# Will this change to a Trainium2 kernel pass its check?

The kernel runs 3 model parts in a row (wan, longf, mobilellm) on the 8 cores of one Trainium2 chip. It is written with Tile and Bass and kept as a source tree under src/, which a build step joins into one file. The check builds it, runs it in the instruction-level simulator with the race detector on, and compares the outputs with a reference. The source before the change passes.

## The change

~~~diff
--- a/src/common/attend.py
+++ b/src/common/attend.py
@@ -7,7 +7,7 @@
 def columns_of(k):
     return k.shape[1] if len(k.shape) == 2 else k.shape[1] * k.shape[2]
 class Attend:
-    def __init__(self, kit, s, units, wide, out_bank, heat=(), refill=(0, None), banks=(0, 1, 2), step=None):
+    def __init__(self, kit, s, units, wide, out_bank, heat=(), refill=(None, None), banks=(0, 1, 2), step=None):
         self.banks, self.step = banks, step or (lambda n, place: None)
         self.back = 2 if wide else len(banks)
         self.refill = refill
--- a/src/longf/attend.py
+++ b/src/longf/attend.py
@@ -28,7 +28,7 @@
             kit.nc.scalar.preload_act_table_set(EXP_SET)
             parts = Parts(kit, s)
             parts.begin()
-            pipe = Attend(kit, s, [unit(kit, s, parts, n) for n in range(2 * C.TILES)], False, lambda n: 5 + n // 2 % 2, banks=(0, 1), step=parts.step)
+            pipe = Attend(kit, s, [unit(kit, s, parts, n) for n in range(2 * C.TILES)], False, lambda n: 5 + n // 2 % 2, [(2, 0)] * 5 + [(2, 1)] * 8, banks=(0, 1), step=parts.step)
             pipe.run()
             parts.finish()
             pipe.finish(sb["l_q"], sb["l_k"], sb["l_v"], sb["upper"], sb["lower"])
--- a/src/mobilellm/attend.py
+++ b/src/mobilellm/attend.py
@@ -33,7 +33,7 @@
         with section(kit, "mobilellm attention") as s:
             tiles = Tiles(kit, s)
             tiles.begin()
-            pipe = Attend(kit, s, [unit(kit, s, tiles, n) for n in range(12)], False, lambda n: place(n)[2], [(2, 2)] * 3 + [(2, 1)] * 12, (0, "m_send0"), (0, 1), tiles.step)
+            pipe = Attend(kit, s, [unit(kit, s, tiles, n) for n in range(12)], False, lambda n: place(n)[2], [(2, 2)] * 3 + [(2, 1)] * 12, banks=(0, 1), step=tiles.step)
             pipe.run()
             tiles.finish()
             pipe.finish(sb["m_qk"], sb["m_raw"], sb["lower"])
--- a/src/mobilellm/project.py
+++ b/src/mobilellm/project.py
@@ -68,6 +68,7 @@
         for i in range(4):
             self.copy(i)
         self.residual()
+        self.s.refill(upto="m_send0")
         self.sums(0)
         self.columns()
         for i in range(1, 4):
@@ -87,8 +88,6 @@
             self.add(n // 2 + 1)
         if n in (0, 2, 4) and place == "last":
             self.turn(n // 2 + 1)
-        if n == 6 and place == "last":
-            self.s.sp.after(self.s.pe)
     def finish(self):
         s, sb, ps = self.s, self.kit.sb, self.kit.ps
         s.finish(s.dve, sb["m_rstd"], sb["m_ra"], sb["m_rb"], sb["m_rot"], sb["m_cos2"], sb["m_sin2"], sb["m_yt"], sb["m_xt"], sb["m_raw"])
~~~

## Review

The diff changes the default of refill in Attend, adds heat to the longf attention and moves a refill call into mobilellm/project.py. This look opens src/common/attend.py, the first file of the diff: where are refill, heat and banks used, and on which engines?

~~~text
$ cat -n src/common/attend.py | sed -n '1,80p'
1	from src.common.base import ACT, ALU, AX
2	from src.common.warm import warm
3	class Unit:
4	    def __init__(self, q, keys, values, out, store, masks=(), ready=None):
5	        self.q, self.keys, self.values, self.out, self.store, self.masks, self.ready = q, keys, values, out, store, masks, ready
6	        self.width = 128 * len(values)
7	def columns_of(k):
8	    return k.shape[1] if len(k.shape) == 2 else k.shape[1] * k.shape[2]
9	class Attend:
10	    def __init__(self, kit, s, units, wide, out_bank, heat=(), refill=(0, None), banks=(0, 1, 2), step=None):
11	        self.banks, self.step = banks, step or (lambda n, place: None)
12	        self.back = 2 if wide else len(banks)
13	        self.refill = refill
14	        self.kit, self.s, self.units, self.wide, self.out_bank, self.heat = kit, s, units, wide, out_bank, heat
15	        self.probs, self.turns = (kit.sb[name + "_wide" * wide] for name in ("prob", "prob_t"))
16	        self.scored, self.topped, self.exped, self.ready, self.turned, self.emptied, self.mixed = ({} for _ in range(7))
17	        self.freed = {}
18	    def scores_at(self, n):
19	        return self.kit.pair(n % 2) if self.wide else self.kit.bank(self.banks[n % self.back])
20	    def turned_at(self, n):
21	        return self.kit.pair(2) if self.wide else self.kit.bank(3 + n % 2)
22	    def scores(self, n):
23	        pe, u = self.s.pe, self.units[n]
24	        if u.ready:
25	            pe.after(*u.ready())
26	        if n >= self.back:
27	            pe.after(self.s.act, self.exped[n - self.back])
28	        p, at = self.scores_at(n), 0
29	        for k in u.keys:
30	            width = columns_of(k)
31	            masks = [(b, m) for b, m in u.masks if at <= 128 * b < at + width]
32	            last = pe.engine.matmul(p[:, at:at + width], lhsT=u.q, rhs=k, start=True, stop=not masks)
33	            for j, (b, m) in enumerate(masks):
34	                last = pe.engine.matmul(p[:, 128 * b:128 * b + 128], lhsT=self.kit.sb["ident"][:], rhs=self.kit.sb[m][:], start=False, stop=j == len(masks) - 1)
35	            at += width
36	        self.scored[n] = pe.did(last)
37	    def column(self, n, j):
38	        return self.kit.sb["att_stat"][:, 4 * (n % 4) + j:4 * (n % 4) + j + 1]
39	    def top(self, n):
40	        dve, u = self.s.dve, self.units[n]
41	        dve.after(self.s.pe, self.scored[n])
42	        if n >= 4:
43	            dve.after(self.s.act, self.exped[n - 4])
44	        self.topped[n] = dve.did(dve.engine.tensor_reduce(out=self.column(n, 0), in_=self.scores_at(n)[:, 0:u.width], axis=AX.X, op=ALU.max, negate=True))
45	    def exp(self, n):
46	        act, u = self.s.act, self.units[n]
47	        act.after(self.s.dve, self.topped[n])
48	        if n >= 3:
49	            act.after(self.s.pe, self.turned[n - 3])
50	        if n >= 4:
51	            act.after(self.s.dve, self.ready[n - 4])
52	        self.exped[n] = act.did(act.engine.activation(self.prob(n), self.scores_at(n)[:, 0:u.width], ACT.Exp, bias=self.column(n, 0), accum_out=self.column(n, 1)))
53	    def prob(self, n):
54	        return self.probs[:, n % 3, 0:self.units[n].width]
55	    def diagonal(self, n):
56	        dve = self.s.dve
57	        dve.after(self.s.act, self.exped[n])
58	        if n >= 3:
59	            dve.after(self.s.pe, self.turned[n - 3])
60	        dve.did(dve.engine.reciprocal(out=self.column(n, 2), in_=self.column(n, 1)))
61	        dve.after(dve)
62	        diag = self.kit.sb["diag"][:, n % 3, :]
63	        self.ready[n] = dve.did(dve.engine.tensor_scalar(out=diag, in0=self.kit.sb["ident"][:], scalar1=self.column(n, 2), scalar2=None, op0=ALU.mult))
64	    def turn(self, n):
65	        pe, act, dve, u = self.s.pe, self.s.act, self.s.dve, self.units[n]
66	        pe.after(dve, self.ready[n])
67	        back = 1 if self.wide else 2
68	        if n >= back:
69	            for line, count in self.emptied[n - back]:
70	                pe.after(line, count)
71	        t, prob, ends = self.turned_at(n), self.prob(n), {}
72	        for b in range(u.width // 128):
73	            last = pe.engine.matmul(t[:, b * 128:(b + 1) * 128], lhsT=prob[:, b * 128:(b + 1) * 128], rhs=self.kit.sb["diag"][:, n % 3, :], start=True, stop=True)
74	            if b == 3:
75	                ends[512] = pe.did(last)
76	        ends[u.width] = self.turned[n] = ends.get(u.width) or pe.did(last)
77	        out = self.turns[:, n % 3, 0:u.width]
78	        split = [(act, 0, 512), (dve, 512, 1024)] if self.wide and n % 3 == 1 else [(act, 0, u.width)]
79	        self.emptied[n] = []
80	        for line, lo, hi in split:
~~~

Scores use kit.bank(0,1) for longf and mobilellm (line 19), turned banks 3 and 4 (line 21); dve and act read the scores (lines 44 and 52), and line 78 gives the turned banks to act alone when wide is False; lines 1 to 80 do not show the use of refill and heat. This look reads on in the same file: when does the loop call s.refill, and what does a None first element do?

~~~text
$ cat -n src/common/attend.py | sed -n '80,140p'
80	        for line, lo, hi in split:
81	            if n >= 3:
82	                line.after(pe, self.mixed[n - 3])
83	            line.after(pe, ends[hi])
84	            copy = line.engine.activation(out[:, lo:hi], t[:, lo:hi], ACT.Copy) if line is act else line.engine.tensor_copy(out[:, lo:hi], t[:, lo:hi])
85	            self.emptied[n].append((line, line.did(copy)))
86	    def mix(self, n):
87	        pe, u = self.s.pe, self.units[n]
88	        bank = self.out_bank(n)
89	        if bank in self.freed:
90	            pe.after(self.s.dve, self.freed[bank])
91	        for line, count in self.emptied[n]:
92	            pe.after(line, count)
93	        blocks = len(u.values)
94	        for b, v in enumerate(u.values):
95	            rhs = self.turns[:, n % 3, b * 128:(b + 1) * 128]
96	            last = pe.engine.matmul(u.out, lhsT=v, rhs=rhs, start=b == 0, stop=b == blocks - 1)
97	        self.mixed[n] = pe.did(last)
98	        if u.store:
99	            self.s.dve.after(pe, self.mixed[n])
100	            self.freed[bank] = u.store(self.s.dve)
101	    def run(self):
102	        last = len(self.units) - 1
103	        for n in range(last + 4):
104	            for m in ([n] if self.back == 2 else [0, 1] if n == 0 else [n + 1]):
105	                if m <= last:
106	                    self.scores(m)
107	            if n == self.refill[0]:
108	                self.s.refill(self.s.pe, self.scored[n], self.refill[1])
109	            if n < len(self.heat):
110	                warm(self.kit, self.s, *self.heat[n])
111	            if 0 <= n - 1 <= last:
112	                self.exp(n - 1)
113	            if 0 <= n - 2 <= last:
114	                self.diagonal(n - 2)
115	            if n <= last:
116	                self.top(n)
117	            self.step(n, "middle")
118	            if 0 <= n - 2 <= last:
119	                self.turn(n - 2)
120	            if 0 <= n - 3 <= last:
121	                self.mix(n - 3)
122	            self.step(n, "last")
123	    def finish(self, *read):
124	        kit, s = self.kit, self.s
125	        s.finish(s.dve, kit.sb["att_stat"], kit.sb["diag"], *kit.ps, kit.sb["ident"], self.turns)
126	        s.finish(s.act, self.probs, self.turns, *kit.ps)
127	        s.finish(s.pe, self.probs, kit.sb["ident"], self.turns, *[kit.sb["heat"]] * bool(self.heat), *read)
~~~

Lines 107 and 108 show that a None first element skips s.refill, and lines 109 and 110 show that heat calls warm at each step n below the length of the heat list; hence every user on the default loses its refill. This look follows refill, warm, heat and Attend through src: which sections use the default, and where do refill and warm lie?

~~~text
$ grep -rnE 'refill|Attend\(|warm\(|heat|m_send0' src
src/wan/norm.py:34:            warm(kit, s, 2, 8)
src/wan/norm.py:47:            s.finish(s.pe, sb["heat"], kit.ps[1])
src/wan/norm.py:74:        warm(kit, s, 4, 14)
src/wan/norm.py:78:        s.refill(dve, ready, "w_o5")
src/wan/norm.py:85:        s.finish(pe, sb["x_half0"], sb["x_half1"], sb["ident"], sb["halves"], sb["mod_a_rows"], sb["heat"], kit.ps[2])
src/wan/cross.py:85:        warm(kit, s, 2, 6)
src/wan/cross.py:95:        warm(kit, s, 7, 3)
src/wan/cross.py:99:        warm(kit, s, 7, 3)
src/wan/cross.py:104:        s.finish(s.pe, sb["memkv_all"], sb["p2"], sb["p2_t"], sb["heat"], *(sb[f"q2_t{c}"] for c in range(3)))
src/wan/output.py:12:        s.refill(pe, ends[0])
src/wan/cross_output.py:15:            warm(kit, s, 6, 8)
src/wan/cross_output.py:47:            s.finish(pe, *(sb[f"cmix{c}"] for c in range(3)), sb["brow"], sb["ones_sq"], sb["x2_h"], sb["ident"], sb["heat"])
src/wan/up.py:36:                s.refill(pe, n)
src/wan/attention.py:28:            warm(kit, s, 6, 4)
src/wan/attention.py:29:            pipe = Attend(kit, s, [unit(kit, s, n) for n in range(C.HEADS * C.TILES)], True, lambda n: 6 + n % 2, HEAT, REFILL)
src/mobilellm/output.py:24:            warm(kit, s, 0, 4)
src/mobilellm/output.py:49:            s.finish(pe, sb["m_mix_a_all"], sb["m_mix_b_all"], sb["m_yo"], sb["m_x1"], sb["m_sq"], sb["m_xg"], sb["ident"], sb["ident_f"], sb["ones_sq"], sb["heat"], *kit.ps)
src/mobilellm/project.py:67:        warm(self.kit, self.s, 5, 17)
src/mobilellm/up.py:23:        s.refill(*ready[C.BLOCKS])
src/mobilellm/attend.py:36:            pipe = Attend(kit, s, [unit(kit, s, tiles, n) for n in range(12)], False, lambda n: place(n)[2], [(2, 2)] * 3 + [(2, 1)] * 12, (0, "m_send0"), (0, 1), tiles.step)
src/common/warm.py:1:def warm(kit, s, bank, count):
src/common/warm.py:3:        kit.nc.tensor.matmul(kit.bank(bank), lhsT=kit.sb["ident"][:], rhs=kit.sb["heat"][:], start=True, stop=True)
src/common/lines.py:38:            self.refill()
src/common/lines.py:39:    def refill(self, line=None, n=None, upto=None):
src/common/consts.py:6:    ("eps6", [128, 1], F32), ("eps5", [128, 1], F32), ("pick", [72, 9], F32), ("halves", [96, 24], F32), ("heat", [128, 512], BF), ("lower", [128, 128], BF), ("upper", [128, 128], BF),
src/common/consts.py:28:        fills = (("heat", 0.5), ("ident", 1.0), ("ident_f", 1.0), ("lower", 0.0), ("upper", 0.0), ("ones_sq", 1.0), ("eps6", 1e-6), ("eps5", 1e-5))
src/common/consts.py:37:        for name in ("ones_sq", "heat", "eps6", "eps5"):
src/common/attend.py:10:    def __init__(self, kit, s, units, wide, out_bank, heat=(), refill=(0, None), banks=(0, 1, 2), step=None):
src/common/attend.py:13:        self.refill = refill
src/common/attend.py:14:        self.kit, self.s, self.units, self.wide, self.out_bank, self.heat = kit, s, units, wide, out_bank, heat
src/common/attend.py:107:            if n == self.refill[0]:
src/common/attend.py:108:                self.s.refill(self.s.pe, self.scored[n], self.refill[1])
src/common/attend.py:109:            if n < len(self.heat):
src/common/attend.py:110:                warm(self.kit, self.s, *self.heat[n])
src/common/attend.py:127:        s.finish(s.pe, self.probs, kit.sb["ident"], self.turns, *[kit.sb["heat"]] * bool(self.heat), *read)
src/longf/down.py:29:        warm(kit, s, 3, 9)
src/longf/down.py:32:        warm(kit, s, 3, 10)
src/longf/down.py:49:        s.finish(pe, sb["l_hid"], sb["ident"], sb["ones_sq"], sb["l_brow"], sb["l_xn"], sb["l_stat"], sb["ident_f"], sb["heat"], kit.ps[1])
src/longf/output.py:22:        s.refill(upto="m_up2")
src/longf/output.py:23:        warm(kit, s, 3, 5)
(44 lines in all)
~~~

The list shows wan/attention.py:29 passing its own REFILL, so among the Attend calls with visible constructors the longf section loses a default refill; longf's call spells no refill word. This look opens src/common/lines.py, named by the grep at 38 and 39: what does refill do with line, n and upto?

~~~text
$ cat -n src/common/lines.py | sed -n '1,80p'
1	from contextlib import contextmanager
2	class Line:
3	    def __init__(self, engine, sem):
4	        self.engine, self.sem, self.n = engine, sem, 0
5	    def did(self, inst, by=1):
6	        inst.then_inc(self.sem, by)
7	        self.n += by
8	        return self.n
9	    def after(self, line, n=None):
10	        self.engine.wait_ge(line.sem, line.n if n is None else n)
11	class Section:
12	    def __init__(self, kit):
13	        nc, sem = kit.nc, kit.sems
14	        self.kit, self.done, self.loaded, self.read, self.groups = kit, {}, {}, {}, {}
15	        self.pe, self.dve, self.act = Line(nc.tensor, sem["pe"]), Line(nc.vector, sem["dve"]), Line(nc.scalar, sem["act"])
16	        self.pool, self.sp = Line(nc.gpsimd, sem["pool"]), Line(nc.sync, sem["sp"])
17	    def finish(self, line, *tensors, n=None):
18	        self.done.setdefault((line.sem, line.n if n is None else n), []).extend(t[:] for t in tensors)
19	    def load(self, group, tensor, parts, engine=None, reads=()):
20	        engine = engine or self.kit.nc.sync
21	        sem = self.kit.sems[group]
22	        entry = self.groups.setdefault(group, [sem, 0, []])
23	        for dst, src in parts:
24	            engine.dma_start(out=dst, in_=src).then_inc(sem, 16)
25	            entry[1] += 16
26	        entry[2] += [tensor, *reads]
27	    def weights(self, name, line=None):
28	        stream = self.kit.stream
29	        slot = stream.slot(name)
30	        if slot in self.loaded:
31	            (line or self.pe).engine.wait_ge(stream.sems[slot], self.loaded[slot])
32	        return stream.get(name)
33	    def drop(self, name, line=None, n=None, hold=False):
34	        stream, line = self.kit.stream, line or self.pe
35	        self.read[stream.slot(name)] = (line, line.n if n is None else n)
36	        stream.release(name)
37	        if not hold:
38	            self.refill()
39	    def refill(self, line=None, n=None, upto=None):
40	        stream = self.kit.stream
41	        if line:
42	            self.sp.after(line, n)
43	        while (slot := stream.free(upto)) is not None:
44	            if slot in self.read:
45	                self.sp.after(*self.read[slot])
46	            self.loaded[slot] = stream.issue(self.loaded.get(slot, 0))
47	    def prefetch(self, count):
48	        stream = self.kit.stream
49	        for _ in range(count):
50	            slot = stream.free(None)
51	            self.loaded[slot] = stream.issue()
52	    def keep(self, *names):
53	        stream = self.kit.stream
54	        for name in names:
55	            self.read[stream.slot(name)] = (self.pe, self.pe.n)
56	    def close(self):
57	        stream = self.kit.stream
58	        for slot, (line, n) in self.read.items():
59	            if slot not in self.loaded:
60	                self.finish(line, stream.slots[slot], n=n)
61	        for line in (self.pe, self.dve, self.act, self.pool, self.sp):
62	            if line.n:
63	                self.done.setdefault((line.sem, line.n), [])
64	        for sem, n, tensors in self.groups.values():
65	            self.done.setdefault((sem, n), []).extend(t[:] for t in tensors)
66	        for slot, n in self.loaded.items():
67	            self.done.setdefault((stream.sems[slot], n), []).append(stream.slots[slot][:])
68	@contextmanager
69	def section(kit, name):
70	    s = Section(kit)
71	    with kit.tc.tile_critical(name=name, done=s.done):
72	        yield s
73	        s.close()
~~~

Lines 41 and 42 make SP wait for the line handed in, and lines 44 and 45 wait on what this section recorded in read for the slot. This look opens src/mobilellm/project.py, changed by the diff: what do begin and step do, and which SP instructions follow the removed wait at n equal 6?

~~~text
$ cat -n src/mobilellm/project.py | sed -n '36,101p'
36	        for half in range(2):
37	            to, frm = slice(32 * half, 32 * half + 32), slice(32 - 32 * half, 64 - 32 * half)
38	            sin = sb["m_sin2"][:, i, to].unsqueeze(1).to_broadcast([128, 4, 32])
39	            dve.did(nc.vector.tensor_tensor(out=b[:, :, to], in0=x[:, :, frm], in1=sin, op=ALU.mult))
40	    def add(self, i):
41	        nc, sb, dve = self.kit.nc, self.kit.sb, self.s.dve
42	        a, b = (sb[name][:, i % 2, :].rearrange("p (h e) -> p h e", h=4) for name in ("m_ra", "m_rb"))
43	        rot, twice = sb["m_rot"][:, i, :, :], lambda v: v[:, 3:4, :].to_broadcast([128, 2, 64])
44	        dve.after(dve)
45	        dve.did(nc.vector.tensor_tensor(out=rot[:, 0:2, :], in0=a[:, 0:2, :], in1=b[:, 0:2, :], op=ALU.add))
46	        dve.did(nc.vector.tensor_tensor(out=rot[:, 2:4, :], in0=twice(a), in1=twice(b), op=ALU.add))
47	        self.added[i] = dve.did(nc.vector.tensor_tensor(out=rot[:, 4:6, :], in0=a[:, 2:4, :], in1=b[:, 2:4, :], op=ALU.add))
48	    def turn(self, i):
49	        kit, pe, act = self.kit, self.s.pe, self.s.act
50	        pe.after(self.s.dve, self.added[i])
51	        if i:
52	            pe.after(act, self.stored[i - 1])
53	        p, flat = kit.bank16(7)[:, 0:384], kit.sb["m_rot"][:, i, :, :].rearrange("p h e -> p (h e)")
54	        for j in range(3):
55	            last = kit.nc.tensor.transpose(p[:, 128 * j:128 * j + 128], flat[:, 128 * j:128 * j + 128], kit.sb["ident"][:])
56	        act.after(pe, pe.did(last))
57	        self.stored[i] = act.did(kit.nc.scalar.activation(kit.sb["m_qk"][:, i, :, :], p.rearrange("p (a b) -> p a b", a=3), ACT.Copy))
58	    def residual(self):
59	        s, sb, pid = self.s, self.kit.sb, self.kit.pid_sp
60	        half = pid % 2
61	        for i in (1, 3):
62	            s.sp.after(*self.copied[i])
63	        parts = [(sb["m_yo"][:, lo:hi, :], sb["m_xt"][:, ds(at, hi - lo), ds(pid // 2 * 128, 128)]) for lo, hi, at in ((0, 2, half * 4), (2, 5, half * -2 + 2))]
64	        s.load("load_j", sb["m_yo"], parts, reads=[sb["m_xt"]])
65	    def begin(self):
66	        self.kit.nc.scalar.preload_act_table_set(EXP_SET)
67	        warm(self.kit, self.s, 5, 17)
68	        for i in range(4):
69	            self.copy(i)
70	        self.residual()
71	        self.sums(0)
72	        self.columns()
73	        for i in range(1, 4):
74	            self.sums(i)
75	        for i in range(3):
76	            self.empty(i)
77	        self.rotate(0)
78	        self.add(0)
79	        self.turn(0)
80	        self.empty(3)
81	        self.rotate(1)
82	        self.add(1)
83	    def step(self, n, place):
84	        if n in (1, 3) and place == "middle":
85	            self.rotate((n + 3) // 2)
86	        if n in (2, 4) and place == "middle":
87	            self.add(n // 2 + 1)
88	        if n in (0, 2, 4) and place == "last":
89	            self.turn(n // 2 + 1)
90	        if n == 6 and place == "last":
91	            self.s.sp.after(self.s.pe)
92	    def finish(self):
93	        s, sb, ps = self.s, self.kit.sb, self.kit.ps
94	        s.finish(s.dve, sb["m_rstd"], sb["m_ra"], sb["m_rb"], sb["m_rot"], sb["m_cos2"], sb["m_sin2"], sb["m_yt"], sb["m_xt"], sb["m_raw"])
95	        s.finish(s.act, sb["m_raw"], sb["m_yt"], sb["m_xt"], sb["m_rstd"], sb["m_qk"])
96	        s.finish(s.pe, sb["m_r_all"], sb["ident_f"], sb["m_xt"], sb["m_wqkv"], sb["m_rot"])
~~~

In this file SP waits at line 62 on copied 1 and 3; lines 90 and 91 show the wait that the change deletes, with no DMA after it in lines 92 to 96. The added longf heat targets bank 2, and parts.step from the diff runs in longf/project.py: which banks does it use, and when?

~~~text
$ cat -n src/longf/project.py | sed -n '1,66p'
1	from src.common.base import ACT
2	from src.longf import config as C
3	PARTS = ((0, 384), (384, 640))
4	def pieces(x, f, lo, hi):
5	    if lo == 0:
6	        yield 0, 128, x[:, :, f, C.MAIN:C.OWN]
7	        lo = 128
8	    yield lo, hi - lo, x[:, (lo - 128) // C.MAIN:(hi - 128) // C.MAIN, f, 0:C.MAIN]
9	class Parts:
10	    def __init__(self, kit, s):
11	        self.kit, self.s, self.w = kit, s, s.weights("l_qkv")
12	        self.emptied, self.copied, self.free = {}, {}, {}
13	    def copy(self, i):
14	        kit, dve = self.kit, self.s.dve
15	        src = C.slots(kit.sb["l_x"][:], i)
16	        out = kit.sb["l_xt"][:, :, 128 * i:128 * i + 128].rearrange("p f (r u) -> p r f u", r=src.shape[1])
17	        self.copied[i] = dve.did(kit.nc.vector.tensor_copy(out, src))
18	    def features(self, name, part, bank):
19	        kit, pe, act, a = self.kit, self.s.pe, self.s.act, int(name == "l_q")
20	        (lo, hi), p = PARTS[part], kit.bank(bank)
21	        for f in range(C.KT):
22	            for at, n, x in pieces(kit.sb["l_x"], f, lo, hi):
23	                last = kit.nc.tensor.matmul(p[:, at - lo:at - lo + n], lhsT=self.w[:, f, 1 - a, :], rhs=x, start=f == 0 and at == lo, stop=f == C.KT - 1, skip_group_check=True)
24	        act.after(pe, pe.did(last))
25	        bias = kit.sb["l_bq"][:] if a else kit.sb["l_vecs"][:, 1:2]
26	        out = kit.sb[name][:, lo:hi]
27	        n = act.did(kit.nc.scalar.activation(out, p[:, 0:hi - lo], ACT.Identity, scale=C.SCALE if a else 1.0, bias=bias))
28	        self.emptied[name, part] = self.free[bank] = (act, n)
29	    def values(self, i, bank):
30	        kit, pe, dve = self.kit, self.s.pe, self.s.dve
31	        p = kit.bank(bank)[:, 0:128]
32	        if bank in self.free:
33	            pe.after(*self.free[bank])
34	        pe.after(dve, self.copied[i])
35	        kit.nc.tensor.matmul(p, lhsT=kit.sb["ones_sq"][64:65, :], rhs=kit.sb["l_brow"][64:65, 0:128], start=True, stop=False)
36	        for f in range(C.KT):
37	            last = kit.nc.tensor.matmul(p, lhsT=kit.sb["l_xt"][:, f, 128 * i:128 * i + 128], rhs=self.w[:, f, 2, :], start=False, stop=f == C.KT - 1)
38	        dve.after(pe, pe.did(last))
39	        self.free[bank] = self.valued = (dve, dve.did(kit.nc.vector.tensor_copy(kit.sb["l_v"][:, i, :], p)))
40	    def begin(self):
41	        for i in range(2):
42	            self.copy(i)
43	        self.features("l_k", 0, 0)
44	        self.s.refill(self.s.pe)
45	        self.features("l_q", 0, 1)
46	        for i in range(2, C.TILES):
47	            self.copy(i)
48	        self.values(0, 2)
49	        self.values(1, 7)
50	        self.s.pe.after(*self.free[2])
51	    def step(self, n, place):
52	        if place != "last" or n > 4:
53	            return
54	        if n < 2:
55	            bank = (2, 7)[n]
56	            self.s.pe.after(*self.free[bank])
57	            self.features(("l_k", "l_q")[n], 1, bank)
58	        else:
59	            self.values(n, (2, 7, 2)[n - 2])
60	    def finish(self):
61	        s, sb = self.s, self.kit.sb
62	        s.keep("l_qkv")
63	        s.finish(s.dve, sb["l_v"], sb["l_xt"])
64	        s.finish(s.pe, sb["l_x"], sb["l_xt"], sb["ones_sq"], sb["l_brow"])
65	        s.finish(s.act, sb["l_k"], sb["l_q"], sb["l_vecs"], sb["l_bq"])
~~~

Line 59 gives values(4, 2) at n equal 4, its DVE copy out of bank 2 at line 39, and no PE wait after it here; lines 50 and 56 cover only earlier uses. Heat at n equal 5 writes bank 2, and warm itself is not read yet. This look opens the longf call in src/longf/attend.py: what do unit and ready hand to scores(5)?

~~~text
$ cat -n src/longf/attend.py | sed -n '1,45p'
1	from src.common.attend import Attend, Unit
2	from src.common.base import EXP_SET
3	from src.common.exchange import scatter
4	from src.common.lines import section
5	from src.common.rows import OWN, pad
6	from src.longf import config as C
7	from src.longf.project import Parts
8	def unit(kit, s, parts, n):
9	    sb, (i, h) = kit.sb, divmod(n, 2)
10	    lo, hi = max(0, i - 1), min(C.TILES - 1, i + 1)
11	    part, tile = slice(64 * h, 64 * h + 64), slice(128 * i, 128 * i + 128)
12	    o = kit.bank(5 + i % 2)
13	    masks = [(0, "upper")] * (i > 0) + [(hi - lo, "lower")] * (i < C.TILES - 1)
14	    def store(dve):
15	        out = C.slots(sb["l_mix"][:].rearrange("p (r u) -> p r u", u=OWN), i)
16	        return dve.did(dve.engine.tensor_copy(out, o[:, 0:128].rearrange("p (r u) -> p r u", r=out.shape[1])))
17	    return Unit(
18	        q=sb["l_q"][part, tile], keys=[sb["l_k"][part, 128 * lo:128 * hi + 128]], values=[sb["l_v"][:, b, part] for b in range(lo, hi + 1)],
19	        out=o[part, 0:128], store=store if h else None, masks=masks,
20	        ready=None if h else lambda: parts.emptied["l_q", 0 if i < 2 else 1],
21	    )
22	def run(kit):
23	    sb = kit.sb
24	    with section(kit, "longf pad") as s:
25	        pad(s, s.dve, sb["l_mix_all"])
26	    with scatter(kit, [(sb["l_mix_all"][:, 0:8 * OWN].rearrange("p (r u) -> p r u", u=OWN), sb["l_mix"][:])], "R p (S u) -> S p R u"):
27	        with section(kit, "longf attention") as s:
28	            kit.nc.scalar.preload_act_table_set(EXP_SET)
29	            parts = Parts(kit, s)
30	            parts.begin()
31	            pipe = Attend(kit, s, [unit(kit, s, parts, n) for n in range(2 * C.TILES)], False, lambda n: 5 + n // 2 % 2, banks=(0, 1), step=parts.step)
32	            pipe.run()
33	            parts.finish()
34	            pipe.finish(sb["l_q"], sb["l_k"], sb["l_v"], sb["upper"], sb["lower"])
35	            s.finish(s.dve, sb["l_mix"])
~~~

Unit 5 has h equal 1, so line 20 gives ready None, and scores(5) waits by attend.py:26-27 on exped[3] alone. exp(3) waits on topped[3] and turned[0], both issued before values(4, 2). What does warm, named by grep at src/common/warm.py:1, wait on before its matmul?

~~~text
$ cat -n src/common/warm.py | sed -n '1,8p'
1	def warm(kit, s, bank, count):
2	    for _ in range(count):
3	        kit.nc.tensor.matmul(kit.bank(bank), lhsT=kit.sb["ident"][:], rhs=kit.sb["heat"][:], start=True, stop=True)
~~~

The listing of warm.py shows a matmul without a wait. The heat of the diff and Parts.values address bank 2 through kit.bank (longf/project.py:31): where is bank defined, and which tile and bytes does number 2 name?

~~~text
$ grep -rnE 'def (bank|bank16|pair)\b|kit\.ps\b.*=|self\.ps\b' src/common
src/common/base.py:20:    def bank(self, b):
src/common/base.py:21:        return self.ps[b // 2][:, (b % 2) * 512:(b % 2) * 512 + 512]
src/common/base.py:22:    def pair(self, p):
src/common/base.py:23:        return self.ps[p][:, :]
src/common/base.py:24:    def bank16(self, b):
src/common/arena.py:56:        self.ps = [ctx.enter_context(nc.psum_tensor(f"ps{i}", [128, 1024], F32)) for i in range(4)]
~~~

base.py:20-21 maps bank 2 to the first 512 columns of ps[1] for both users. For the refill moved in mobilellm, lines.py:43-46 call stream.free and issue: where are these, and who drops slots with hold?

~~~text
$ grep -rnE 'def (free|issue|release|slot|get)\(|class Stream|hold=True|m_send|m_wqkv|\.keep\(|prefetch\(' src
src/wan/down.py:28:            s.keep(*(f"w_down{half}_{i}" for i in range(5)))
src/wan/cross_output.py:14:            ends = wide(kit, s, "co", list(range(C.KT)), lambda k: sb[f"cmix{k // 4}"][:, k % 4, :], hold=True)
src/wan/mod.py:21:        s.drop(n, hold=True)
src/wan/memkv.py:12:        s.drop(f"w_{name}{i}", hold=True)
src/mobilellm/down.py:40:            ends = matmuls(kit, s, "m_send", ((0, 0, 384, True), (1, 384, 256, True)), 8)
src/mobilellm/down.py:46:                s.drop(f"m_send{i}")
src/mobilellm/output.py:33:                s.drop(f"m_o{i}", hold=True)
src/mobilellm/output.py:46:            s.keep(*(f"m_up{k}" for k in OWN))
src/mobilellm/project.py:17:            last = kit.nc.tensor.matmul(kit.bank(SUMS[i])[:, 0:320], lhsT=kit.sb["m_xt"][:, k, 128 * i:128 * i + 128], rhs=kit.sb["m_wqkv"][:, k, :], start=k == 0, stop=k == 5)
src/mobilellm/project.py:96:        s.finish(s.pe, sb["m_r_all"], sb["ident_f"], sb["m_xt"], sb["m_wqkv"], sb["m_rot"])
src/mobilellm/plan.py:5:    ("m_wqkv", [128, 6, 320], BF, "l_up", "m_attn"),
src/mobilellm/enter.py:24:            s.dve.did(kit.nc.vector.tensor_scalar(out=sb["m_wqkv"][:, k, :], in0=w[:, k, :], scalar1=sb["l_vecs"][:, 26 + k:27 + k], scalar2=None, op0=ALU.mult))
src/mobilellm/enter.py:27:            out = sb["m_wqkv"][:, k, :]
src/mobilellm/enter.py:30:        s.dve.did(kit.nc.vector.tensor_scalar(out=sb["m_wqkv"][:, :, 0:192], in0=sb["m_wqkv"][:, :, 0:192], scalar1=C.SCALE, scalar2=None, op0=ALU.mult))
src/mobilellm/enter.py:31:        s.drop("m_qkv", s.dve, hold=True)
src/mobilellm/enter.py:32:        s.finish(s.dve, sb["m_wqkv"], sb["l_vecs"])
src/mobilellm/up.py:46:            s.drop(f"m_up{k}", hold=True)
src/mobilellm/weights.py:26:    for name, at in (("m_send", half * -512 + 512), ("m_keep", half * 512)):
src/mobilellm/attend.py:36:            pipe = Attend(kit, s, [unit(kit, s, tiles, n) for n in range(12)], False, lambda n: place(n)[2], [(2, 2)] * 3 + [(2, 1)] * 12, (0, "m_send0"), (0, 1), tiles.step)
src/schedule.py:26:        s.prefetch(2)
src/schedule.py:28:        s.prefetch(2)
src/common/lines.py:47:    def prefetch(self, count):
src/common/stream.py:21:class Stream:
src/common/stream.py:36:    def issue(self, count=0):
src/common/stream.py:44:    def slot(self, name):
src/common/stream.py:46:    def free(self, upto):
src/common/stream.py:49:    def release(self, name):
src/common/stream.py:52:    def get(self, name):
src/longf/down.py:24:                s.drop(f"l_down{k // 4}", hold=True)
src/longf/output.py:20:        s.drop("l_o0", hold=True)
src/longf/output.py:21:        s.drop("l_o1", hold=True)
src/longf/project.py:62:        s.keep("l_qkv")
src/longf/up.py:22:                s.drop(f"l_up{m // 4}", hold=True)
~~~

The grep places the stream in src/common/stream.py:21-52, and mobilellm/enter.py:31 drops m_qkv with DVE as reader and hold, outside the section of the pipe. This look opens stream.py: what does free(upto) return, on which engine does issue run, and does anything there wait for a reader?

~~~text
$ cat -n src/common/stream.py | sed -n '1,56p'
1	from src.common.arena import RING_SLOTS, SLOT_BYTES
2	class Load:
3	    def __init__(self, name, shape, parts, whole=False):
4	        size = 2
5	        for d in shape:
6	            size *= d
7	        assert size <= SLOT_BYTES, (name, size)
8	        self.name, self.shape, self.parts, self.whole = name, shape, parts, whole
9	PIECE = 512
10	WHOLE = 1537
11	def pieces(dst, src):
12	    n = dst.shape[-1]
13	    parts = -(-n // PIECE)
14	    if parts == 1 or n % parts or n >= WHOLE:
15	        return [(dst, src)]
16	    size = n // parts
17	    at = (slice(None),) * (len(dst.shape) - 1)
18	    return [(dst[(*at, slice(i * size, (i + 1) * size))], src[(*at, slice(i * size, (i + 1) * size))]) for i in range(parts)]
19	def block(name, src, shape, whole=False):
20	    return Load(name, shape, lambda view: [(view, src)], whole)
21	class Stream:
22	    def __init__(self, kit, loads):
23	        self.nc, self.slots, self.loads = kit.nc, kit.sb.ring, loads
24	        self.at = {load.name: i for i, load in enumerate(loads)}
25	        assert len(self.at) == len(loads)
26	        self.issued, self.released = 0, 0
27	        self.sems = [kit.tc.alloc_semaphore(f"slot{i}") for i in range(RING_SLOTS)]
28	    def view(self, i):
29	        load = self.loads[i]
30	        n = 1
31	        for d in load.shape:
32	            n *= d
33	        flat = self.slots[i % RING_SLOTS][:, 0:n]
34	        dims = " ".join(f"d{j}" for j in range(len(load.shape)))
35	        return flat.rearrange(f"p ({dims}) -> p {dims}", **{f"d{j}": d for j, d in enumerate(load.shape)})
36	    def issue(self, count=0):
37	        i = self.issued
38	        load = self.loads[i]
39	        for dst, src in (piece for pair in load.parts(self.view(i)) for piece in ([pair] if load.whole else pieces(*pair))):
40	            self.nc.sync.dma_start(out=dst, in_=src).then_inc(self.sems[i % RING_SLOTS], 16)
41	            count += 16
42	        self.issued += 1
43	        return count
44	    def slot(self, name):
45	        return self.at[name] % RING_SLOTS
46	    def free(self, upto):
47	        ready = self.issued < min(self.at[upto] if upto else len(self.loads), self.released + RING_SLOTS)
48	        return self.issued % RING_SLOTS if ready else None
49	    def release(self, name):
50	        assert self.at[name] == self.released, (name, self.loads[self.released].name)
51	        self.released += 1
52	    def get(self, name):
53	        i = self.at[name]
54	        assert self.released <= i < self.issued, (name, i, self.released, self.issued)
55	        return self.view(i)
~~~

stream.py:40 issues on nc.sync, without a wait for a reader, and line 47 bounds free by the released count and by upto or the number of loads; a slot dropped in a section and not loaded again there is closed by lines.py:58-60, whose enforcement in tile_critical stays unread. The bank 2 hazard weighs most: what do the docs say about how the race detector judges unordered accesses?

~~~text
$ grep -rnE '[Rr]ace.{0,12}detect|vector clock|happens.before|detect_race' docs
(library or docs, not printed)
~~~

The docs answer the question: docs/trainium-docs/memories/02-psum.md:206 says that two engines' unordered accesses to one PSUM bank and quadrant are reported as a conflict, whatever their bytes. Lines.py and stream.py do not show the ordering of a ring slot across sections. The open question for the run: does the warm matmul at n equal 5 collide with the DVE copy of bank 2?

## Verdict

1. The change adds heat to the longf pipe (zero matmuls for n 0 to 4, one in bank 2 for n 5 to 12), drops the default refill, moves the mobilellm refill into begin and deletes an SP wait.
2. Bank 2, before: longf/project.py:59 runs values(2, 2) and values(4, 2). Lines 32-33 and 56 make PE wait before Parts reuses the bank; lines 38 and 39 let DVE copy it out after PE. After values(4, 2) Parts does not use bank 2 again, so PE needed no wait there.
3. Bank 2, now: values(4, 2) is issued at n 4, "last" (attend.py:122). At n 5 PE runs scores(5), then warm (lines 104-110). warm.py:1-3 has no wait. Unit 5 has h 1, so ready is None (longf/attend.py:20), and scores(5) waits for exped[3] (attend.py:26-27). exp(3) depends on topped[3] and turned[0], issued before that DVE copy. Nothing orders the warm write after the copy's read: this should fire. The docs say that such unordered bank accesses are reported.
4. Dropped longf refill: project.py:44 already refills until free returns None (lines.py:43), and no drop follows in the lines read; closed.
5. mobilellm refill: stream.py:46-48 bounds it by the same released count; lines.py:45 adds waits for slots in read. Readers from earlier sections are guarded by the section's done list, whose enforcement is unread: open, but likely covered.
6. Deleted SP wait: no SP instruction follows it in project.py:92-96; likely harmless.
The bank 2 race weighs most.

Forecast: data race.

## The check

~~~text
tile_stack_wan_longf_mobilellm.py: 50 modules, 2297 lines
E   concourse.bass_interp.WorkerRaceCondition: Worker process crashed during simulation: 1 (exit code 1), 2 (exit code 1), 3 (exit code 1), 4 (exit code 1), 5 (exit code 1), 6 (exit code 1), 7 (exit code 1), 8 (exit code 1)
E   Worker 1 raised bass_rust.PsumBankConflict: PSUM bank conflict (core 0): PE WRITE(ps1) and the earlier DVE READ(ps1) both use PSUM bank 2, partitions 0-31, and nothing orders them: the earlier instruction is DVE instruction #256 and engine PE is only synchronized with DVE instructions through #253. Two engines may not access one 2048-byte PSUM bank within the same 32-partition quadrant at the same time, reads included and whether or not their bytes overlap (here partitions 0-127 on DVE and 0-127 on PE): the bank is one single-ported RAM per partition and the hardware does not arbitrate. On trn2 the NEFF runs to completion and NRT reports TRAINIUM_NC_ERROR_TYPE_PSUM_COLLISION (NRT_EXEC_COMPLETED_WITH_ERR, code 1004), a colliding read can return corrupted data and a colliding Activation or DVE write is mostly dropped; measured for every pairing of a PE write, an Activation read or write and a DVE read or write in one block, clean across quadrants and across banks. Order the two with a semaphore wait, or put them on different banks. (neuron-cc's scheduler fences such pairs, in a pas
E   Prior Instruction I-4299 : DVE TensorCopy wait:S[pe]>=226 out=[dt.bfloat16@timed_kernel/l_v_217_set+512:[[640, 128], [1, 128]]] in=[dt.float32@ps1_set:[[1024, 128], [1, 128]]]  update:S[dve]++1 layer=timed_kernel
E   Current Instruction I-4304 :  PE Matmult out=[dt.float32@ps1_set:[[1024, 128], [1, 512]]] in=[dt.bfloat16@timed_kernel/heat_136_set:[[512, 128], [1, 512]], dt.bfloat16@timed_kernel/ident_138_set:[[128, 128], [1, 128]]] start_tensor_calc=True stop_tensor_calc=True tile_size=(128, 128) tile_position=(0, 0)  layer=timed_kernel
E   Prior READ AP: PhysicalAccessPattern(ap=[[1024, 128], [1, 128]], offset=0, dtype=dt.float32, dynamic_ap_info=None, memref='ps1', memsetref='ps1_set', shape_register=None, bass_ap=None)
E   Current WRITE AP: PhysicalAccessPattern(ap=[[1024, 128], [1, 512]], offset=0, dtype=dt.float32, dynamic_ap_info=None, memref='ps1', memsetref='ps1_set', shape_register=None, bass_ap=None)
E   Prior Instruction Traceback:
E     File "test_sim_stack_wan_longf_mobilellm.py", line 1161, in test_tile_stack_wan_longf_mobilellm
E       _rtest()
E     File "test_sim_stack_wan_longf_mobilellm.py", line 867, in test_tile_stack_wan_longf_mobilellm
E       _ret = tile_stack_wan_longf_mobilellm_kernel(tc, ins, outs)
E     File "src/main.py:7, in tile_stack_wan_longf_mobilellm_kernel
E       schedule__run(tc, ins, outs)
E     File "src/schedule.py:118, in schedule__run
E       y0_hi = schedule__longf_layer(kit)
E     File "src/schedule.py:71, in schedule__longf_layer
E       longf_attend__run(kit)
E     File "src/longf/attend.py:32, in longf_attend__run
E       pipe.run()
E     File "src/common/attend.py:122, in run
E       self.step(n, "last")
E     File "src/longf/project.py:59, in step
E       self.values(n, (2, 7, 2)[n - 2])
E     File "src/longf/project.py:39, in values
E       self.free[bank] = self.valued = (dve, dve.did(kit.nc.vector.tensor_copy(kit.sb["l_v"][:, i, :], p)))
E   Current Instruction Traceback:
E     File "test_sim_stack_wan_longf_mobilellm.py", line 1161, in test_tile_stack_wan_longf_mobilellm
E       _rtest()
E     File "test_sim_stack_wan_longf_mobilellm.py", line 867, in test_tile_stack_wan_longf_mobilellm
E       _ret = tile_stack_wan_longf_mobilellm_kernel(tc, ins, outs)
E     File "src/main.py:7, in tile_stack_wan_longf_mobilellm_kernel
E       schedule__run(tc, ins, outs)
E     File "src/schedule.py:118, in schedule__run
E       y0_hi = schedule__longf_layer(kit)
E     File "src/schedule.py:71, in schedule__longf_layer
E       longf_attend__run(kit)
E     File "src/longf/attend.py:32, in longf_attend__run
E       pipe.run()
E     File "src/common/attend.py:110, in run
E       common_warm__warm(self.kit, self.s, *self.heat[n])
E     File "src/common/warm.py:3, in common_warm__warm
E       kit.nc.tensor.matmul(kit.bank(bank), lhsT=kit.sb["ident"][:], rhs=kit.sb["heat"][:], start=True, stop=True)
E   (The other workers' errors are in this exception's `raised`, and on stderr.)
1 failed
~~~

## Finding the cause

The run confirmed the bank 2 race: I-4299, the DVE copy of longf/project.py:39, and I-4304, the matmul of warm.py:3, with PE synchronized to DVE #253 while the copy is #256. A cure must also leave the mobilellm part sound, so mobilellm/attend.py, a file of the diff, is opened: what surrounds its pipe?

~~~text
$ cat -n src/mobilellm/attend.py | sed -n '1,45p'
1	from src.common.attend import Attend, Unit
2	from src.common.exchange import deliver
3	from src.common.lines import section
4	from src.mobilellm import config as C
5	from src.mobilellm.project import Tiles
6	def place(n):
7	    return (n // 2, n % 2, 5 + n // 2 % 2) if n < 8 else (n - 8, 2, 5 + n % 2)
8	def sends(kit, me):
9	    if me >= C.GROUPS:
10	        return None
11	    sb, part = kit.sb, slice(me % 2 * 64, me % 2 * 64 + 64)
12	    return [
13	        [(sb["m_mix_a_all"][:, me, :], sb["m_mix_a"][:, i, :]) for i in range(4)],
14	        [(sb["m_mix_b_all"][part, me // 2, :], sb["m_mix_b"][:, i, :]) for i in range(4)],
15	    ]
16	def unit(kit, s, tiles, n):
17	    sb, (i, h, bank) = kit.sb, place(n)
18	    part = slice(64, 128) if h == 1 else slice(0, 64)
19	    o = kit.bank(bank)
20	    def store(dve):
21	        out, src = (sb["m_mix_a"], o[:, 0:128]) if h == 1 else (sb["m_mix_b"], o[0:64, 0:128])
22	        count = dve.did(dve.engine.tensor_copy(out[:, i, :], src))
23	        if i == 3:
24	            s.finish(dve, out, n=count)
25	        return count
26	    return Unit(
27	        q=sb["m_qk"][part, i, 2 if h == 2 else 0, :], keys=[sb["m_qk"][part, 0:i + 1, 1, :]], values=[sb["m_raw"][:, b, 256:320] for b in range(i + 1)],
28	        out=o[part, 0:128], store=store if h else None, masks=[(i, "lower")], ready=(lambda: (s.act, tiles.stored[i])) if h == 0 else None,
29	    )
30	def run(kit):
31	    sb = kit.sb
32	    with deliver(kit, [sb["m_mix_a_all"][:], sb["m_mix_b_all"][:]], lambda me: sends(kit, me), C.GROUPS):
33	        with section(kit, "mobilellm attention") as s:
34	            tiles = Tiles(kit, s)
35	            tiles.begin()
36	            pipe = Attend(kit, s, [unit(kit, s, tiles, n) for n in range(12)], False, lambda n: place(n)[2], [(2, 2)] * 3 + [(2, 1)] * 12, banks=(0, 1), step=tiles.step)
37	            pipe.run()
38	            tiles.finish()
39	            pipe.finish(sb["m_qk"], sb["m_raw"], sb["lower"])
~~~

For the cure, bank 7 is another bank that Parts uses (longf/project.py:49, 55 and 59); which lines of src name bank 7 or ps[3], and could a longf attention access meet a warm matmul there?

~~~text
$ grep -rnE 'bank(16)?\(7\)|ps\[3\]|pair\(3\)|\(2, 7|, 7\)' src
src/wan/norm.py:75:        ready = mod.apply_first(kit, s, kit.bank(7)[:, 0:24])
src/wan/norm.py:86:        s.finish(dve, sb["mod"], sb["vecs"], kit.ps[0], kit.ps[1], kit.ps[3])
src/wan/mod.py:35:    cond, vecs = kit.bank(7)[:, 0:3], kit.bank16(6)[:, 0:90]
src/wan/mod.py:40:    s.finish(act, kit.ps[3])
src/wan/mod.py:44:    s.finish(dve, sb["vecs"], kit.ps[3])
src/wan/mod.py:69:            cols, rows = kit.bank(7)[:, 0:24], kit.bank(6)[0:12, 0:256]
src/wan/mod.py:72:            s.finish(s.dve, sb["mod_b"], sb["mod_b_row"], kit.ps[3])
src/wan/mod.py:78:        psum = kit.bank(7)[:, 0:48]
src/wan/mod.py:92:        s.finish(dve, sb["mod"], sb["gate_rows"], sb["vecs"], kit.ps[2], kit.ps[3])
src/wan/memkv.py:23:    s.finish(s.act, kit.ps[2], kit.ps[3], sb["mem_t"])
src/wan/memkv.py:34:    s.finish(s.dve, sb["mk"], sb["g_ck"], kit.ps[3])
src/wan/qkv.py:59:            memkv.keys(kit, s, kit.bank(7)[:, 0:C.G])
src/wan/qkv.py:79:        s.finish(s.act, sb["memkv"], kit.ps[3])
src/wan/qkv.py:99:            psum = kit.bank(7)[:, 0:9]
src/wan/qkv.py:108:            s.finish(s.act, sb["eps6"], kit.ps[3])
src/wan/qkv.py:119:            s.finish(s.act, sb["memkv"], kit.ps[3])
src/mobilellm/down.py:27:        s.finish(s.dve, kit.ps[3], sb["m_part_oth"])
src/mobilellm/output.py:47:            s.finish(dve, kit.ps[1], kit.ps[2], kit.ps[3], sb["m_x1"])
src/mobilellm/project.py:53:        p, flat = kit.bank16(7)[:, 0:384], kit.sb["m_rot"][:, i, :, :].rearrange("p h e -> p (h e)")
src/common/consts.py:13:    return out.reshape(2, 72, 9)
src/longf/project.py:49:        self.values(1, 7)
src/longf/project.py:55:            bank = (2, 7)[n]
src/longf/project.py:59:            self.values(n, (2, 7, 2)[n - 2])
src/longf/enter.py:23:        p = kit.bank16(7)[:, 0:68]
src/longf/enter.py:29:        s.finish(s.dve, kit.sb["l_vecs"], kit.sb["l_bq"], kit.ps[3])
~~~

Mobilellm attention runs inside deliver (mobilellm/attend.py:32), and no longf attention line besides longf/project.py:49, 55 and 59 matches bank 7 there. The deleted SP wait and the earlier refill depend on how a section starts and ends: where does lib define tile_critical and its done handling?

~~~text
$ grep -rnE 'def tile_critical|tile_critical\(' lib/concourse/tile.py
(nothing)
~~~

That grep in lib/concourse/tile.py matched nothing, so it did not show the definition of tile_critical. Lines.py:71 passes done= to it for every section: which files and lines of lib mention it?

~~~text
$ grep -rnE tile_critical lib/concourse
(library or docs, not printed)
~~~

The grep pointed to lib/concourse/tile_rust.pyi:849 for the definition of tile_critical. What does it say of entry waits, exit and the semaphores in done?

~~~text
$ cat -n lib/concourse/tile_rust.pyi | sed -n '849,928p'
(library or docs, not printed)
~~~

For tile_critical the stub gives a signature alone and does not show what done promises. The page docs/trainium-docs/programming-models/02-tile.md, printed by the race detector grep, covers Tile's vector clock and done=: which of its lines state how a section's instructions wait for earlier sections?

~~~text
$ grep -rnE done= docs/trainium-docs/programming-models/02-tile.md
(library or docs, not printed)
~~~

The grep pointed to 02-tile.md lines 118 to 160, where line 147 says that values count from a section's entry. The deleted SP wait and the earlier refill turn on the rest: which waits does a section with done= make on earlier tensors?

~~~text
$ cat -n docs/trainium-docs/programming-models/02-tile.md | sed -n '130,176p'
(library or docs, not printed)
~~~

The page describes done= as an ordering shared by Tile and the kernel (02-tile.md:149): Tile's part includes waits in the body for what came before on its instructions' tensors (line 153), and the kernel's part is a list of duties, the first being to list true values (line 168). The earlier mobilellm refill is thus likely still ordered behind earlier readers of its slots. The patch moves the longf warm matmuls to bank 7. Does the check pass when the warm matmul at n equal 5 no longer meets the copy of values(4, 2)?

The message names the DVE TensorCopy I-4299 reading ps1 (DVE #256) and the PE matmul I-4304 writing it, while PE is synchronized with DVE through #253. At n 4, "last", longf/project.py:59 runs values(4, 2), whose copy at line 39 reads bank 2. At n 5 scores(5) waits for exped[3], then attend.py:110 runs warm in bank 2 without a wait. The added heat list of longf/attend.py set this off. Bank 7 is last used by Parts in values(3, 7), at n 3. Its copy precedes diagonal(2) on DVE, and turn(2) at n 4 makes PE wait for ready[2] (attend.py:66), so a warm matmul in bank 7 at n 5 comes after that copy.

~~~diff
--- a/src/longf/attend.py
+++ b/src/longf/attend.py
@@ -28,7 +28,7 @@
             kit.nc.scalar.preload_act_table_set(EXP_SET)
             parts = Parts(kit, s)
             parts.begin()
-            pipe = Attend(kit, s, [unit(kit, s, parts, n) for n in range(2 * C.TILES)], False, lambda n: 5 + n // 2 % 2, [(2, 0)] * 5 + [(2, 1)] * 8, banks=(0, 1), step=parts.step)
+            pipe = Attend(kit, s, [unit(kit, s, parts, n) for n in range(2 * C.TILES)], False, lambda n: 5 + n // 2 % 2, [(7, 0)] * 5 + [(7, 1)] * 8, banks=(0, 1), step=parts.step)
             pipe.run()
             parts.finish()
             pipe.finish(sb["l_q"], sb["l_k"], sb["l_v"], sb["upper"], sb["lower"])
~~~

The bank 2 conflict should disappear, because the eight warm matmuls write bank 7 after its last DVE copy was waited for by turn(2). The kernel likely passes; the earlier mobilellm refill and the deleted SP wait are not expected to raise a further error.

~~~text
tile_stack_wan_longf_mobilellm.py: 50 modules, 2297 lines
Relative error of output 0 in the simulator: 2.557e-03
Relative error of output 1 in the simulator: 4.870e-03
Relative error of output 2 in the simulator: 6.203e-03
1 passed
~~~

## Why

The heat list added in src/longf/attend.py makes src/common/attend.py:110 issue a warm matmul into bank 2 at n 5. At n 4, longf/project.py:59 had issued values(4, 2), whose DVE copy at line 39 reads that bank. warm.py:1-3 has no wait, scores(5) waits for exped[3], and exp(3) waits for topped[3] and turned[0], all issued before the copy, so nothing ordered the PE write after it. The run raised PsumBankConflict: the copy was DVE #256, and PE was synchronized through #253. Moving only the heat, to bank 7, made the check pass: turn(2) makes PE wait for ready[2], which follows the DVE copy of values(3, 7).

In longf attention, a PE write into a bank DVE had copied out failed with no PE wait reaching that copy, and held with one on its count (free[2]) or a later one (ready[2]).

Read before the verdict: src/common/attend.py:1-80, src/common/attend.py:80-140, src/common/lines.py:1-80, src/mobilellm/project.py:36-101, src/longf/project.py:1-66, src/longf/attend.py:1-45, src/common/warm.py:1-8, src/common/stream.py:1-56.
